# Will this change to a Trainium2 kernel pass its check?

The kernel runs 3 model parts in a row (vitl, musicgen, llama1b) on the 8 cores of one Trainium2 chip. It is written with Tile and Bass and kept as a source tree under src/, which a build step joins into one file. The check builds it, runs it in the instruction-level simulator with the race detector on, and compares the outputs with a reference. The source before the change passes.

## The change

~~~diff
--- a/src/llama1b/down.py
+++ b/src/llama1b/down.py
@@ -6,9 +6,10 @@
 def run(k):
     nc, w, (sliced, mm, out) = k.nc, k.stream.w[L + "w_down"], k.s_heads[:3]
     ps = k.banks.f(6)[:ROWS, :OUT]
+    pid = nc.sync.partition_id()
     done = {(sliced, 16): whole(k.uT, k.uSlice), (mm, 1): whole(*k.hidAll, *w.pieces, k.ident), (out, 1): whole(k.lown, k.banks.t[6])}
     with k.tc.tile_critical(name="llama_down", done=done):
-        nc.sync.dma_start(out=k.uSlice[:], in_=k.uT[:, bass.ds(k.pid * 2, 2), :]).then_inc(sliced, 16)
+        nc.sync.dma_start(out=k.uSlice[:], in_=k.uT[:, bass.ds(pid * 2, 2), :]).then_inc(sliced, 16)
         nc.tensor.wait_ge(sliced, 16)
         for b in range(2):
             nc.tensor.matmul(ps[:, b * P : (b + 1) * P], k.uSlice[:, b, :], k.ident[:], start=b == 0, stop=False, skip_group_check=True)
--- a/src/musicgen/blocks.py
+++ b/src/musicgen/blocks.py
@@ -1,4 +1,4 @@
-from src.common import exchange, heads, mlp, outproj, selfattn
+from src.common import exchange, heads, mlp, outproj, rows_out, selfattn
 from src.common.dims import ACT, OWN, P
 from src.common.order import whole
 from src.musicgen.config import L
@@ -13,8 +13,9 @@
             k.nc.gpsimd.tensor_copy(out, k.hAll[kt // 4][:, :, kt % 4, :]).then_inc(moved, 1)
 def attention(k):
     lhs = lambda kt, t: k.hT[kt][:, t * P : (t + 1) * P]
+    spread(k)
+    rows_out.send(k, 0)
     with exchange.opened(k, [k.mixR[:]]) as cc:
-        spread(k)
         heads.project(k, L, common_blocks.hT_all(k), lhs, [*k.hAll, *k.hT], None, 14)
         selfattn.attend(k, L, True)
         common_blocks.scatter_mix(k, cc)
--- a/src/musicgen/source.py
+++ b/src/musicgen/source.py
@@ -26,6 +26,6 @@
         one.then_inc(mm, 1)
         nc.vector.wait_ge(mm, 1)
         nc.vector.tensor_copy(k.ckvOwn[:], both).then_inc(out, 1)
-    with exchange.opened(k, [exchange.flat(k.ckv)]) as cc:
+    with exchange.opened(k, [exchange.flat(k.ckv)], stream="rows") as cc:
         exchange.gather(cc, 0, exchange.flat(k.ckv), exchange.flat(k.ckvOwn))
 
--- a/src/schedule.py
+++ b/src/schedule.py
@@ -40,7 +40,7 @@
     vectors.load(k, vectors.FIRST, k.nc.scalar)
     consts.build(k)
     load(weights.START)
-    vectors.load(k, vectors.REST, k.nc.sync)
+    vectors.load(k, vectors.REST, k.nc.gpsimd)
     inputs.run(k)
     load(weights.VITL_OUT, (k.go, 2))
     load(weights.VITL_FEED_FORWARD, (k.go, 3))
@@ -51,21 +51,19 @@
 def vitl_layer(k):
     vitl.attention(k)
     vectors.turn(k, vectors.REST, 4)
+    source.run(k)
     vitl.output(k)
     vitl.feed_forward(k)
-    source.run(k)
     with vitl.opened_h(k) as cc:
         finish.run(k)
         vitl.gather_h(k, cc)
     k.stream.load(weights.MUSICGEN_HEADS, (k.go, 5))
 def musicgen_layer(k):
     musicgen.attention(k)
-    rows_out.send(k, 0)
     k.stream.load(weights.MUSICGEN_OUT[:1], (k.go, 6))
     rows_out.store(k, 0)
     k.stream.load(weights.MUSICGEN_OUT[1:])
     musicgen.output(k)
-    k.stream.load(weights.CROSS)
     cross.queries(k)
     k.stream.load(weights.MUSICGEN_FEED_FORWARD, (k.go, 7))
     cross.attend(k)
--- a/src/vitl/inputs.py
+++ b/src/vitl/inputs.py
@@ -10,12 +10,12 @@
             k.nc.scalar.dma_start(out=k.xs[t][:], in_=k.ins[L + "x"][t * P : (t + 1) * P, :]).then_inc(came[t], 16)
         k.nc.scalar.preload_act_table_set(rownorm.TABLE)
 def run(k):
-    nc = k.nc
+    pool = k.nc.gpsimd
     own, rows, mem = k.sems("inputs", "own rows mem")
-    k.pid = nc.sync.partition_id()
+    pid = pool.partition_id()
     with k.tc.tile_critical(name="vitl_inputs", done={(own, 16): whole(k.own), (rows, 32): whole(k.bias_rows), (mem, 16): whole(k.mem)}):
-        nc.sync.dma_start(out=k.own[:], in_=k.ins[L + "x"][bass.ds(k.pid * OWN, OWN), :]).then_inc(own, 16)
+        pool.dma_start(out=k.mem[:], in_=k.ins["musicgen_mem"][:, :]).then_inc(mem, 16)
+        pool.dma_start(out=k.own[:], in_=k.ins[L + "x"][bass.ds(pid * OWN, OWN), :]).then_inc(own, 16)
         for i, name in enumerate(("b_o", "b_down")):
-            nc.sync.dma_start(out=k.bias_rows[32 * i : 32 * i + 1, :], in_=k.ins[L + name].rearrange("(a f) -> a f", a=1)).then_inc(rows, 16)
-        nc.sync.dma_start(out=k.mem[:], in_=k.ins["musicgen_mem"][:, :]).then_inc(mem, 16)
+            pool.dma_start(out=k.bias_rows[32 * i : 32 * i + 1, :], in_=k.ins[L + name].rearrange("(a f) -> a f", a=1)).then_inc(rows, 16)
 
--- a/src/weights.py
+++ b/src/weights.py
@@ -5,12 +5,11 @@
 def named(layer, *entries):
     return tuple((layer + name, *rest) for name, *rest in entries)
 FIRST = named(VITL, *HEADS)
-START = named(VITL, OUT, *FEED_FORWARD) + named(MUSICGEN, ("w_ck", 1), ("w_cv", 1), *HEADS)
+START = named(VITL, OUT) + named(MUSICGEN, ("w_ck", 1), ("w_cv", 1)) + named(VITL, *FEED_FORWARD) + named(MUSICGEN, *HEADS)
 VITL_OUT = named(MUSICGEN, (*OUT, 0, 6))
 VITL_FEED_FORWARD = named(MUSICGEN, (*OUT, 6, 8), ("w_cq", 8))
 VITL_FINISH = named(MUSICGEN, ("w_co", 8, 0, 6))
 MUSICGEN_HEADS = named(MUSICGEN, ("w_co", 8, 6, 8), *FEED_FORWARD) + named(LLAMA, ("w_gate", 16, 0, 6))
 MUSICGEN_OUT = named(LLAMA, ("w_gate", 16, 6, 16), ("w_up", 16))
-CROSS = named(LLAMA, ("w_down", 8, 0, 3))
-MUSICGEN_FEED_FORWARD = named(LLAMA, ("w_down", 8, 3, 8))
+MUSICGEN_FEED_FORWARD = named(LLAMA, ("w_down", 8))
 
~~~

## Review

The change moves loads between queues, moves source.run, rows_out.send and spread, and drops k.pid. In which order does src/schedule.py run the layers, and which semaphore gates do its loads carry?

~~~text
$ cat -n src/schedule.py | sed -n '1,80p'
1	from src import weights
2	from src.common import consts, heads, mlp, outproj, rownorm, rows_out, selfattn, vectors
3	from src.common.stream import Stream
4	from src.llama1b import down, gate_up
5	from src.llama1b import plan as llama_plan
6	from src.llama1b import rows as llama_rows
7	from src.musicgen import blocks as musicgen
8	from src.musicgen import cross
9	from src.musicgen import plan as musicgen_plan
10	from src.musicgen import source
11	from src.vitl import blocks as vitl
12	from src.vitl import finish, inputs, norm_in
13	from src.vitl import plan as vitl_plan
14	def place(k):
15	    k.col, k.cols, k.vec_rows = {}, [], {}
16	    vitl_plan.place(k)
17	    rownorm.place(k)
18	    heads.place(k)
19	    selfattn.place(k)
20	    outproj.place(k)
21	    mlp.place(k)
22	    norm_in.place(k)
23	    finish.place(k)
24	    musicgen_plan.place(k)
25	    llama_plan.place(k)
26	    rows_out.place(k)
27	    k.stream = Stream(k)
28	    (k.go,) = k.sems("stream", "go")
29	def run(k):
30	    place(k)
31	    with k.tc.manual_schedule():
32	        start(k)
33	        vitl_layer(k)
34	        musicgen_layer(k)
35	        llama_layer(k)
36	def start(k):
37	    load = k.stream.load
38	    inputs.positions(k)
39	    load(weights.FIRST, (k.s_x[1], 16))
40	    vectors.load(k, vectors.FIRST, k.nc.scalar)
41	    consts.build(k)
42	    load(weights.START)
43	    vectors.load(k, vectors.REST, k.nc.sync)
44	    inputs.run(k)
45	    load(weights.VITL_OUT, (k.go, 2))
46	    load(weights.VITL_FEED_FORWARD, (k.go, 3))
47	    load(weights.VITL_FINISH, (k.go, 4))
48	    norm_in.run(k)
49	    vectors.turn(k, vectors.FIRST, 0)
50	    norm_in.gains(k)
51	def vitl_layer(k):
52	    vitl.attention(k)
53	    vectors.turn(k, vectors.REST, 4)
54	    vitl.output(k)
55	    vitl.feed_forward(k)
56	    source.run(k)
57	    with vitl.opened_h(k) as cc:
58	        finish.run(k)
59	        vitl.gather_h(k, cc)
60	    k.stream.load(weights.MUSICGEN_HEADS, (k.go, 5))
61	def musicgen_layer(k):
62	    musicgen.attention(k)
63	    rows_out.send(k, 0)
64	    k.stream.load(weights.MUSICGEN_OUT[:1], (k.go, 6))
65	    rows_out.store(k, 0)
66	    k.stream.load(weights.MUSICGEN_OUT[1:])
67	    musicgen.output(k)
68	    k.stream.load(weights.CROSS)
69	    cross.queries(k)
70	    k.stream.load(weights.MUSICGEN_FEED_FORWARD, (k.go, 7))
71	    cross.attend(k)
72	    musicgen.cross_output(k)
73	    musicgen.feed_forward(k)
74	def llama_layer(k):
75	    with llama_rows.opened(k) as cc:
76	        llama_rows.run(k)
77	        llama_rows.send(k, cc)
78	    rows_out.send(k, 1)
79	    rows_out.store(k, 1)
80	    with gate_up.opened(k) as cc:
~~~

src/schedule.py lines 36-73 showed the order: source.run after vitl.feed_forward, rows_out.send after musicgen.attention, and loads gated by k.go 2 to 7. How does src/common/stream.py issue loads and place pieces?

~~~text
$ cat -n src/common/stream.py | sed -n '1,40p'
1	from src.common.arena import RING
2	from src.common.dims import P
3	from src.common.order import whole
4	SLOTS = 8
5	RUN = 512
6	class Weight:
7	    def __init__(self, step):
8	        self.step, self.pieces = step, []
9	    def at(self, kt):
10	        return self.pieces[kt // self.step][:, kt % self.step, :]
11	class Stream:
12	    def __init__(self, k):
13	        self.k, self.at, self.n, self.w = k, 0, 0, {}
14	        self.sem = k.sems("stream", " ".join(f"s{i}" for i in range(SLOTS)))
15	    def load(self, plan, hold=None):
16	        nc, done, count = self.k.nc, {}, [0] * SLOTS
17	        with self.k.tc.tile_critical(name="stream", done=done):
18	            if hold is not None:
19	                nc.sync.wait_ge(*hold)
20	            for name, pieces, *some in plan:
21	                src = self.k.ins[name]
22	                kts, cols = src.shape[0] // P, src.shape[1]
23	                view = src.rearrange("(a p) c -> p a c", p=P)
24	                step = kts // pieces
25	                w = self.w.setdefault(name, Weight(step))
26	                for i in range(*some or (0, pieces)):
27	                    size = step * cols * 2
28	                    if self.at + size > RING:
29	                        self.at = 0
30	                    t = self.k.arena.place(f"{name}_{i}", [P, step, cols], offset=self.k.arena.ring + self.at)
31	                    self.at += size
32	                    s = self.n % SLOTS
33	                    if count[s]:
34	                        nc.sync.wait_ge(self.sem[s], 16 * count[s])
35	                    run = dict(max_dma_last_dim=RUN) if step == 1 else {}
36	                    nc.sync.dma_start(out=t[:], in_=view[:, i * step : (i + 1) * step, :], **run).then_inc(self.sem[s], 16)
37	                    count[s] += 1
38	                    done[(self.sem[s], 16 * count[s])] = whole(t)
39	                    self.n += 1
40	                    w.pieces.append(t)
~~~

Stream.load puts its hold wait and pieces on nc.sync, rotates eight semaphores, restarts count at zero per block, and wraps at RING (lines 15-40). Which engines, banks and tiles does source.run use, which must now sit between vitl.attention and vitl.output?

~~~text
$ cat -n src/musicgen/source.py | sed -n '1,30p'
1	from src.common import exchange
2	from src.common.dims import P
3	from src.common.order import whole
4	from src.musicgen.config import L
5	from src.musicgen.plan import MT
6	def run(k):
7	    nc, w = k.nc, k.stream.w
8	    turned, copied, mm, out = k.s_mlp[:4]
9	    ps = k.banks.h(5)[:, : MT * P].rearrange("p (k r) -> p k r", k=MT)
10	    both = k.banks.f(6)[:, : 2 * P].rearrange("p (i c) -> p i c", i=2)
11	    done = {(turned, 1): whole(k.mem, k.ident), (copied, 1): whole(k.banks.t[5])}
12	    done |= {(mm, 1): whole(k.memT, *w[L + "w_ck"].pieces, *w[L + "w_cv"].pieces), (out, 1): whole(k.ckvOwn, k.banks.t[6])}
13	    with k.tc.tile_critical(name="source", done=done):
14	        for kt in range(MT):
15	            one = nc.tensor.transpose(ps[:, kt, :], k.mem[:, kt * P : (kt + 1) * P], k.ident[:])
16	        one.then_inc(turned, 1)
17	        nc.vector.wait_ge(turned, 1)
18	        nc.vector.tensor_copy(k.memT[:], ps).then_inc(copied, 1)
19	        nc.tensor.wait_ge(copied, 1)
20	        for i, name in enumerate(("w_ck", "w_cv")):
21	            for kt in range(MT):
22	                a, b = w[L + name].at(kt), k.memT[:, kt, :]
23	                if i:
24	                    a, b = b, a
25	                one = nc.tensor.matmul(both[:, i, :], a, b, start=kt == 0, stop=kt == MT - 1)
26	        one.then_inc(mm, 1)
27	        nc.vector.wait_ge(mm, 1)
28	        nc.vector.tensor_copy(k.ckvOwn[:], both).then_inc(out, 1)
29	    with exchange.opened(k, [exchange.flat(k.ckv)]) as cc:
30	        exchange.gather(cc, 0, exchange.flat(k.ckv), exchange.flat(k.ckvOwn))
~~~

source.run uses banks 5 and 6, k.s_mlp[:4] and k.ckvOwn (source.py 8-28). Its last lines rest on the collective object from exchange.opened. What do gather and scatter do with the collective?

~~~text
$ cat -n src/common/exchange.py | sed -n '1,12p'
1	from src.common.dims import CORES
2	GROUP = [list(range(CORES))]
3	def opened(k, outs, stream=None):
4	    return k.tc.collective(replica_groups=GROUP, shared_outs=outs, sems=len(outs), stream=stream)
5	def gather(cc, i, every, mine, pattern="R p f -> S p R f"):
6	    inc = cc.remote_dma_broadcast_einops(every, mine, remote_sem=cc.sems[i], repeat=pattern)
7	    cc.wait_inc(cc.sems[i], inc, acquire=[every])
8	def scatter(cc, i, got, mine, pattern="R p S f -> S p R f"):
9	    inc = cc.remote_dma_broadcast_einops(got, mine, remote_sem=cc.sems[i], rearrange=pattern)
10	    cc.wait_inc(cc.sems[i], inc, acquire=[got])
11	def flat(t):
12	    return t[:].rearrange("p r k t -> p r (k t)") if len(t.shape) == 4 else t[:].rearrange("p k t -> p (k t)")
~~~

The change gives source.py's collective stream="rows" in place of the default None. Which lines in lib/concourse/tile.py define collective and treat its stream?

~~~text
$ grep -rnE 'def collective\(|named stream|stream: |in_turn|SETS_IN_TURN|entry barrier' lib/concourse/tile.py
(library or docs, not printed)
~~~

The grep gave lib/concourse/tile.py line 2266 as the start of collective. What does collective do there with stream and shared_outs?

~~~text
$ cat -n lib/concourse/tile.py | sed -n '2266,2340p'
(library or docs, not printed)
~~~

Lines 2266-2336 showed that collective hands shared_outs and stream on to _collective_alloc, but not the ordering or slot reuse. What rules follow for streams and the ring of semaphores at lines 2337-2415?

~~~text
$ cat -n lib/concourse/tile.py | sed -n '2337,2416p'
(library or docs, not printed)
~~~

Lines 2337-2382 ask for alternate_barrier_sems=True where the transfers in a collective's body leave some pair of cores in a group untied; source's gather is a broadcast in the one group of 8 cores. Hazards to settle: ring offsets after the START reorder, banks 5-6, barrier counts, Pool queue order. Moving source.run ahead of output may put memT, ckvOwn or ckv over live tiles. Where are all tiles placed?

~~~text
$ grep -rnE 'place\(.*(\[|shape)|ar\.(big|mid|wide)' src
src/vitl/plan.py:4:    k.xs = [ar.place(f"xs{t}", [P, D], offset=ar.big + 2 * D * t) for t in range(3)]
src/vitl/plan.py:5:    k.hT = [ar.place(f"hT{kt}", [P, TOK], offset=ar.big + 6144 + 768 * kt) for kt in range(KT)]
src/vitl/plan.py:6:    k.vst6, k.vst2, k.vroot = ar.place("vst6", [P, 3, 2, 6], F32), ar.place("vst2", [P, 3, 2], F32), ar.place("vroot", [P, 3], F32)
src/vitl/plan.py:7:    k.own = ar.place("own", [OWN, D], offset=ar.wide + 5120)
src/vitl/plan.py:8:    k.bias_rows = ar.place("bias_rows", [33, D])
src/vitl/plan.py:9:    k.b_q8 = ar.place("b_q8", [P, 1], F32)
src/vitl/plan.py:10:    k.hAll = [ar.place(f"hAll{c}", [P, 8, KT // 2, OWN]) for c in range(2)]
src/vitl/plan.py:11:    k.mixR = ar.place("mixR", [P, 8, OWN])
src/musicgen/plan.py:5:    at = ar.wide
src/musicgen/plan.py:6:    k.mem, k.memT = ar.place("mem", [P, MT * P], offset=at), ar.place("memT", [P, MT, P], offset=at + 1536)
src/musicgen/plan.py:7:    k.ckvOwn = ar.place("ckvOwn", [P, 2, P], offset=at + 3072)
src/musicgen/plan.py:8:    k.ckv = ar.place("ckv", [P, 8, 2, P])
src/musicgen/plan.py:9:    at = ar.mid
src/musicgen/plan.py:10:    k.cp, k.cpT = ar.place("cp", [P, 8, P], offset=at), ar.place("cpT", [P, 8, P], offset=at + 2048)
src/musicgen/plan.py:11:    k.cq, k.cmix = ar.place("cq", [P, KT, PAD], offset=at + 4096), ar.place("cmix", [P, KT, PAD], offset=at + 5120)
src/musicgen/plan.py:12:    k.clow, k.ctotal = ar.place("clow", [P, 8], F32), ar.place("ctotal", [P, 8], F32)
src/common/selfattn.py:8:    k.prob = [ar.place(f"prob{i}", [P, TOK], offset=at + 2304 + 768 * i) for i in range(3)]
src/common/selfattn.py:9:    k.probT = ar.place("probT", [P, 2, TILES, TOK], offset=at + 4608)
src/common/selfattn.py:10:    k.mixT = ar.place("mixT", [P, TOK], offset=at + 9216)
src/common/selfattn.py:11:    k.low, k.total = ar.place("low", [P, UNITS], F32), ar.place("total", [P, UNITS], F32)
src/common/arena.py:12:    def place(self, name, shape, dtype=BF16, offset=None):
src/common/stream.py:30:                    t = self.k.arena.place(f"{name}_{i}", [P, step, cols], offset=self.k.arena.ring + self.at)
src/common/mlp.py:9:    k.sig = [ar.place(f"sig{i}", [P, TOK], F32, offset=ar.mid + 1536 * i) for i in range(2)]
src/common/mlp.py:10:    k.hidT = ar.place("hidT", [P, HT, TOK], offset=ar.mid + 3072)
src/common/mlp.py:11:    k.part = [ar.place(f"part{g}", [P, 8, 2 * OWN], offset=ar.big + 1536 * g) for g in range(PIECES)]
src/common/mlp.py:12:    k.parts = [ar.place(f"parts{g}", [P, 8, 2 * OWN], offset=ar.big + 6144 + 1536 * g) for g in range(PIECES)]
src/common/consts.py:8:    k.ident, k.causal, k.ones = (ar.place(n, [P, P]) for n in ("ident", "causal", "ones"))
src/common/consts.py:9:    k.minus_half, k.eps, k.ones32 = ar.place("minus_half", [P, 1], F32), ar.place("eps", [P, 1], F32), ar.place("ones32", [P, P], F32)
src/common/consts.py:10:    k.zeros = ar.place("zeros", [P, HALF])
src/common/vectors.py:11:    rows = k.arena.place("rows_" + tag, [total, P], offset=k.arena.wide + 4096 + 256 * len(k.cols))
src/common/vectors.py:12:    cols = k.arena.place("cols_" + tag, [P, total + 4], F32)
src/common/heads.py:7:    k.qT, k.kT = ar.place("qT", [P, TOK], offset=at), ar.place("kT", [P, TOK], offset=at + 768)
src/common/heads.py:8:    k.v = ar.place("v", [P, TILES, P], offset=at + 1536)
src/common/rownorm.py:8:    k.st6, k.st2, k.root = ar.place("st6", [OWN, 2, 6], F32), ar.place("st2", [OWN, 3], F32), ar.place("root", [OWN, 1], F32)
src/common/rownorm.py:9:    k.hn = [ar.place(f"hn{c}", [OWN, HALF]) for c in range(2)]
src/common/rownorm.py:10:    k.hi, k.lo = ar.place("hi", [OWN, D]), ar.place("lo", [OWN, D])
src/common/rownorm.py:11:    k.hTmp = ar.place("hTmp", [P, KT, OWN])
src/common/rownorm.py:12:    k.hOwn = [ar.place(f"hOwn{c}", [P, KT // 2, OWN]) for c in range(2)]
src/llama1b/plan.py:5:    k.uOwn = [ar.place(f"uOwn{c}", [P, KT // 2, MINE]) for c in range(2)]
src/llama1b/plan.py:6:    at = ar.mid
(55 lines in all)
~~~

Which lines use k.mem, memT, ckv, own, bias_rows or k.pid, and so bound their lifetimes?

~~~text
$ grep -rnE 'k\.mem\b|memT|ckv|k\.own\b|bias_rows|k\.pid|vec_rows|k\.cols\b' src
src/vitl/norm_in.py:41:    done[(even, 4)] += whole(k.cols[0])
src/vitl/norm_in.py:42:    done[(odd, 4)] += whole(k.cols[0])
src/vitl/inputs.py:15:    k.pid = nc.sync.partition_id()
src/vitl/inputs.py:16:    with k.tc.tile_critical(name="vitl_inputs", done={(own, 16): whole(k.own), (rows, 32): whole(k.bias_rows), (mem, 16): whole(k.mem)}):
src/vitl/inputs.py:17:        nc.sync.dma_start(out=k.own[:], in_=k.ins[L + "x"][bass.ds(k.pid * OWN, OWN), :]).then_inc(own, 16)
src/vitl/inputs.py:19:            nc.sync.dma_start(out=k.bias_rows[32 * i : 32 * i + 1, :], in_=k.ins[L + name].rearrange("(a f) -> a f", a=1)).then_inc(rows, 16)
src/vitl/inputs.py:20:        nc.sync.dma_start(out=k.mem[:], in_=k.ins["musicgen_mem"][:, :]).then_inc(mem, 16)
src/vitl/plan.py:7:    k.own = ar.place("own", [OWN, D], offset=ar.wide + 5120)
src/vitl/plan.py:8:    k.bias_rows = ar.place("bias_rows", [33, D])
src/vitl/finish.py:9:    done = {(k.s_fold, 2): whole(*k.parts, k.bias_rows, k.ones, k.lo)}
src/vitl/finish.py:10:    done |= rownorm.norm_done(k, turned, k.cols[1]) | rownorm.pair_done(k, False)
src/vitl/finish.py:15:        fold.rows(k, y, [k.hi, k.lo], k.bias_rows[32:33, :], k.s_fold, (4, 12))
src/vitl/blocks.py:20:    with k.tc.tile_critical(name="vitl_bias", done={(scaled, 1): whole(k.b_q8, k.cols[0])}):
src/vitl/blocks.py:24:        heads.project(k, L, lambda kt: k.hT[kt][:], lhs, [*k.hT, k.b_q8, k.cols[0]], (k.b_q8[:], vec(k, L + "b_k")))
src/vitl/blocks.py:25:        selfattn.attend(k, L, False, vec(k, L + "b_v"), k.cols[:1])
src/vitl/blocks.py:30:        outproj.run(k, L + "out", w, lhs, [k.mixR, k.own, k.bias_rows], [k.own], k.bias_rows[0:1, :], L + "g_m", L + "b_m", True, (6, 14), True, ACT.Sigmoid)
src/musicgen/cross.py:51:                one = nc.tensor.matmul(mix[g // 2][head[e], m % 4, :], k.ckv[:, m, 1, head[e]], k.cpT[:, m, 64 * e : 64 * e + OWN], start=True, stop=True)
src/musicgen/cross.py:58:    done |= {(turn, GROUPS): whole(k.cp) + warm.spun(k), (even, GROUPS): whole(*k.banks.t[4:6]), (mixed, 2): whole(k.cpT, k.ckv)}
src/musicgen/cross.py:64:                    one = nc.tensor.matmul(s[g][head[e], m % 2, :], k.cq[head[e], m, :], k.ckv[head[e], m, 0, :], start=True, stop=True)
src/musicgen/source.py:11:    done = {(turned, 1): whole(k.mem, k.ident), (copied, 1): whole(k.banks.t[5])}
src/musicgen/source.py:12:    done |= {(mm, 1): whole(k.memT, *w[L + "w_ck"].pieces, *w[L + "w_cv"].pieces), (out, 1): whole(k.ckvOwn, k.banks.t[6])}
src/musicgen/source.py:15:            one = nc.tensor.transpose(ps[:, kt, :], k.mem[:, kt * P : (kt + 1) * P], k.ident[:])
src/musicgen/source.py:18:        nc.vector.tensor_copy(k.memT[:], ps).then_inc(copied, 1)
src/musicgen/source.py:22:                a, b = w[L + name].at(kt), k.memT[:, kt, :]
src/musicgen/source.py:28:        nc.vector.tensor_copy(k.ckvOwn[:], both).then_inc(out, 1)
src/musicgen/source.py:29:    with exchange.opened(k, [exchange.flat(k.ckv)]) as cc:
src/musicgen/source.py:30:        exchange.gather(cc, 0, exchange.flat(k.ckv), exchange.flat(k.ckvOwn))
src/musicgen/plan.py:6:    k.mem, k.memT = ar.place("mem", [P, MT * P], offset=at), ar.place("memT", [P, MT, P], offset=at + 1536)
src/musicgen/plan.py:7:    k.ckvOwn = ar.place("ckvOwn", [P, 2, P], offset=at + 3072)
src/musicgen/plan.py:8:    k.ckv = ar.place("ckv", [P, 8, 2, P])
src/schedule.py:15:    k.col, k.cols, k.vec_rows = {}, [], {}
src/common/mlp.py:23:        done[(hid, HT)] += whole(*k.sig, k.cols[1])
src/common/vectors.py:11:    rows = k.arena.place("rows_" + tag, [total, P], offset=k.arena.wide + 4096 + 256 * len(k.cols))
src/common/vectors.py:13:    k.cols.append(cols)
src/common/vectors.py:15:    k.vec_rows[tag] = rows, cols, total, turned, copied
src/common/vectors.py:23:    nc, (rows, cols, total, turned, copied) = k.nc, k.vec_rows[group[0][0]]
src/common/outproj.py:10:    done |= rownorm.norm_done(k, turned, k.cols[1])
src/llama1b/down.py:11:        nc.sync.dma_start(out=k.uSlice[:], in_=k.uT[:, bass.ds(k.pid * 2, 2), :]).then_inc(sliced, 16)
src/llama1b/gate_up.py:15:    done = {(gain, 2 * KT): whole(k.cols[1]), (square, 2): [], (total, 2): whole(k.usq, k.ones, k.ones32, k.diag), (mean, 2): whole(*k.banks.t[2:4]), (root, 2): whole(k.minus_half, k.ident)}
~~~

vitl.attention, with selfattn, now precedes source.run, with vectors.turn between them. Which banks does selfattn hold at its end, and does its done list release banks 5 and 6 before source writes?

~~~text
$ cat -n src/common/selfattn.py | sed -n '1,80p'
1	from src.common import warm
2	from src.common.dims import ACT, ALU, AXIS_X, F32, P, TOK
3	from src.common.order import whole
4	TILES = TOK // P
5	UNITS = 2 * TILES
6	def place(k):
7	    ar, at = k.arena, k.arena.mid
8	    k.prob = [ar.place(f"prob{i}", [P, TOK], offset=at + 2304 + 768 * i) for i in range(3)]
9	    k.probT = ar.place("probT", [P, 2, TILES, TOK], offset=at + 4608)
10	    k.mixT = ar.place("mixT", [P, TOK], offset=at + 9216)
11	    k.low, k.total = ar.place("low", [P, UNITS], F32), ar.place("total", [P, UNITS], F32)
12	    k.s_attend = k.sems("attend", "score low exp total norm turn even odd mix out")
13	def attend(k, layer, causal, bias=None, reads=()):
14	    nc = k.nc
15	    score, low, exp, total, norm, turn, even, odd, mixed, out = k.s_attend
16	    keys = lambda u: (u // 2 + 1) * P if causal else TOK
17	    head = lambda u: slice(64 * (u % 2), 64 * (u % 2) + 64)
18	    s = lambda u: k.banks.f(u % 4)[:, : keys(u)]
19	    p = lambda u: k.prob[u % 3][:, : keys(u)]
20	    column = lambda t, u: t[:, u : u + 1]
21	    turned = lambda u: k.banks.h(4 + u % 2)[:, : keys(u)].rearrange("p (r q) -> p r q", q=P)
22	    queries = lambda t: slice(t * P, (t + 1) * P)
23	    mix = lambda t: k.banks.f((6, 2, 3)[t])[:, :P]
24	    def scores(u):
25	        if u >= 4:
26	            nc.tensor.wait_ge(exp, u - 3)
27	        one = nc.tensor.matmul(s(u), k.qT[head(u), queries(u // 2)], k.kT[head(u), : keys(u)], start=True, stop=not causal)
28	        if causal:
29	            one = nc.tensor.matmul(s(u)[:, keys(u) - P :], k.ident[:], k.causal[:], start=False, stop=True)
30	        one.then_inc(score, 1)
31	    def lowest(u):
32	        nc.vector.wait_ge(score, u + 1)
33	        nc.vector.tensor_reduce(column(k.low, u), s(u), AXIS_X, ALU.max, negate=True).then_inc(low, 1)
34	    def exponents(u):
35	        nc.scalar.wait_ge(low, u + 1)
36	        if u >= 3:
37	            nc.scalar.wait_ge(turn, u - 2)
38	        nc.scalar.activation(p(u), s(u), ACT.Exp, bias=column(k.low, u), accum_out=column(k.total, u)).then_inc(exp, 1)
39	    def normed(u):
40	        nc.vector.wait_ge(exp, u + 1)
41	        nc.vector.reciprocal(column(k.total, u), column(k.total, u)).then_inc(total, 1)
42	        nc.vector.wait_ge(total, u + 1)
43	        nc.vector.tensor_scalar(p(u), p(u), column(k.total, u), None, ALU.mult).then_inc(norm, 1)
44	    def turns(u):
45	        nc.tensor.wait_ge(norm, u + 1)
46	        if u >= 2:
47	            nc.tensor.wait_ge(odd if u % 2 else even, u // 2)
48	        for r in range(keys(u) // P):
49	            one = nc.tensor.transpose(turned(u)[:, r, :], p(u)[:, r * P : (r + 1) * P], k.ident[:])
50	        one.then_inc(turn, 1)
51	    def evacuate(u):
52	        dst = k.probT[:, u % 2, : keys(u) // P, queries(u // 2)]
53	        if u % 2:
54	            nc.scalar.wait_ge(turn, u + 1)
55	            nc.scalar.copy(dst, turned(u)).then_inc(odd, 1)
56	        else:
57	            nc.vector.wait_ge(turn, u + 1)
58	            nc.vector.tensor_copy(dst, turned(u)).then_inc(even, 1)
59	    def mixes(t):
60	        nc.tensor.wait_ge(even, t + 1)
61	        nc.tensor.wait_ge(odd, t + 1)
62	        last = t if causal else TILES - 1
63	        for e in range(2):
64	            for r in range(last + 1):
65	                one = nc.tensor.matmul(mix(t)[head(e), :], k.v[:, r, head(e)], k.probT[:, e, r, queries(t)], start=r == 0, stop=r == last)
66	        one.then_inc(mixed, 1)
67	    def mix_out(t):
68	        nc.vector.wait_ge(mixed, t + 1)
69	        if bias is not None:
70	            nc.vector.tensor_scalar(k.mixT[:, queries(t)], mix(t), bias, None, ALU.add).then_inc(out, 1)
71	        else:
72	            nc.vector.tensor_copy(k.mixT[:, queries(t)], mix(t)).then_inc(out, 1)
73	    done = {(score, UNITS): whole(k.qT, k.kT), (low, UNITS): [], (exp, UNITS): whole(k.low, *k.banks.t[:2]), (total, UNITS): []}
74	    done |= {(norm, UNITS): whole(k.total), (turn, UNITS): whole(*k.prob, *([k.causal] if causal else [])), (mixed, TILES): whole(k.probT, k.v) + warm.spun(k)}
75	    done |= {(even, TILES): whole(k.banks.t[4]), (odd, TILES): whole(k.banks.t[5])}
76	    done |= {(out, TILES): whole(k.mixT, *k.banks.t[2:4], k.banks.t[6], *reads)}
77	    with k.tc.tile_critical(name=layer + "attend", done=done):
78	        for u in range(4):
79	            scores(u)
80	        for u in range(UNITS):
~~~

The listings showed mem, memT, ckvOwn, rows_ and own apart in the wide area, ckv on its own offset, k.pid in inputs and down only; attend frees banks 4-6. Pool order and streams are still open. Collective slots form one ring that both streams share, and Tile notes turns and tokens. Which lines of lib/concourse/tile.py are on a slot that passes between tokens, or on another stream?

~~~text
$ grep -rnE '_note_turns|_taking_of|def manual_schedule|_collective_token|COLLECTIVE_SLOTS|def take_collective_slots|issue_order_token|other stream|another stream' lib/concourse/tile.py
(library or docs, not printed)
~~~

The listing pointed to tile.py line 749, a docstring line on collectives in another stream. What does that passage say, and could it apply to source's gather?

~~~text
$ cat -n lib/concourse/tile.py | sed -n '736,800p'
(library or docs, not printed)
~~~

Lines 736-782 hold the wait_inc docstring; source's wait_inc, called in exchange.gather, stands inside its own collective's block (source.py 29-30). Dynamic loads on Pool stay open. Does the check agree that nothing breaks?

## Verdict

1. Ring: START loads the same pieces in another order. Stream.load (stream.py 26-40) places them in trace order, waits before a slot's second use within a block, and ties each piece to its count. source, vitl.output, vitl.feed_forward and musicgen.attention read them before MUSICGEN_OUT is traced. Merging w_down keeps its order and puts its first three pieces, which CROSS loaded without a gate, under go 7 as well; the go increments were not read.
2. source.run moves ahead of output. mem, memT and ckvOwn lie at wide+0, 1536 and 3072; the vector rows start at 4096 and own at 5120. ckv has its own offset. attend's done list (selfattn.py 73-76) releases banks 4, 5 and 6. source leaves banks 0 and 1 alone.
3. Stream rows: source's gather is a broadcast in the one group of 8 cores, and its wait_inc stands inside its own collective's block.
4. Pool loads keep their semaphores and totals (own 16, rows 32, mem 16); k.pid has no reader left. A register offset on Pool was not closed by a read line; it weighs most, and likely holds.

Forecast: passes.

## The check

~~~text
tile_stack_vitl_musicgen_llama1b.py: 36 modules, 1127 lines
Relative error of output 0 in the simulator: 3.893e-03
Relative error of output 1 in the simulator: 6.054e-03
Relative error of output 2 in the simulator: 7.048e-03
1 passed
~~~

## What the pass rests on

The check passed with relative errors 3.893e-03, 6.054e-03 and 7.048e-03, so Pool's register offset held in this run. A candidate for removal is the (mem, 16) wait that source needs. Does docs/ say how tile_critical uses done, and whether DMAs of one queue complete in order?

~~~text
$ grep -rnE 'done=|same queue|complete (in|out of) order|in-order completion|queue.*FIFO|FIFO.*queue' docs
(library or docs, not printed)
~~~

Which lines of lib/concourse/tile.py define tile_critical and check its done list against the accesses?

~~~text
$ grep -rnE 'def tile_critical|done: |done\b.*(assert|must|refus|every|each)' lib/concourse/tile.py
(nothing)
~~~

The docs grep pointed to 02-tile.md lines 118-160: done values count from a section's entry, and the DMA page names the full increment as the order. What rules do those lines set for a tile listed under a different count?

~~~text
$ cat -n docs/trainium-docs/programming-models/02-tile.md | sed -n '116,164p'
(library or docs, not printed)
~~~

Lines 137-162 showed that Tile makes later code that depends on what the body does with a tile named in done= wait for the count beside that tile (for all of them, if several name it), and that a semaphore may stand there with no tiles. The docs grep also pointed to docs/trainium-docs/engines/05-dma-engines.md line 131 on ordering. Can a later load's completion cover an earlier one there?

~~~text
$ cat -n docs/trainium-docs/engines/05-dma-engines.md | sed -n '127,140p'
(library or docs, not printed)
~~~

Line 131 is on the ordering of the HWDGE queues of SP and ACT; whether the completion of own could cover a mem load issued before it on Pool's queue stays open. Does the check fail once k.mem waits on own's count and its load stands behind own's?

source.run now reads k.mem ahead of vitl.output, and the Pool queue now loads it. The entry (mem, 16): whole(k.mem) in inputs.py makes the PE transposes of source wait for that load. The patch lists k.mem under (own, 16) instead and issues the mem load behind the own load, so that the completion of own cannot stand for it. The transposes then wait for another load's count, and nothing that was read orders the DMA write of k.mem ahead of their reads: likely a data race.

~~~diff
--- a/src/vitl/inputs.py
+++ b/src/vitl/inputs.py
@@ -13,9 +13,9 @@
     pool = k.nc.gpsimd
     own, rows, mem = k.sems("inputs", "own rows mem")
     pid = pool.partition_id()
-    with k.tc.tile_critical(name="vitl_inputs", done={(own, 16): whole(k.own), (rows, 32): whole(k.bias_rows), (mem, 16): whole(k.mem)}):
+    with k.tc.tile_critical(name="vitl_inputs", done={(own, 16): whole(k.own, k.mem), (rows, 32): whole(k.bias_rows), (mem, 16): []}):
+        pool.dma_start(out=k.own[:], in_=k.ins[L + "x"][bass.ds(pid * OWN, OWN), :]).then_inc(own, 16)
         pool.dma_start(out=k.mem[:], in_=k.ins["musicgen_mem"][:, :]).then_inc(mem, 16)
-        pool.dma_start(out=k.own[:], in_=k.ins[L + "x"][bass.ds(pid * OWN, OWN), :]).then_inc(own, 16)
         for i, name in enumerate(("b_o", "b_down")):
             pool.dma_start(out=k.bias_rows[32 * i : 32 * i + 1, :], in_=k.ins[L + name].rearrange("(a f) -> a f", a=1)).then_inc(rows, 16)
 
~~~

The build should succeed, and the run should stop with the race detector's RaceCondition on mem, between the Pool queue's DMA write and a PE transpose of source.run.

~~~text
tile_stack_vitl_musicgen_llama1b.py: 36 modules, 1127 lines
E   concourse.bass_interp.WorkerRaceCondition: Worker process crashed during simulation: 1 (exit code 1), 2 (exit code 1), 3 (exit code 1), 4 (exit code 1), 5 (exit code 1), 6 (exit code 1), 7 (exit code 1), 8 (exit code 1)
E   Worker 1 raised bass_rust.RaceCondition: Single-core race (core 0)
E   READ(timed_kernel/mem_145) without proper synchronization with prior op WRITE(timed_kernel/mem_145) that updates inputs_mem to 16, but this READ only waited on inputs_mem >= 0. The prior op is SDMA packets on SWDGE queue 0 (qPoolDynamic) engines 0,1,2,3,4,5,6,7,8,9,10,11,12,13,14,15 (#11 on engine 0).
E   Prior Instruction I-329 :  PL DMACopy out=[dt.bfloat16@timed_kernel/mem_145_set:[[768, 128], [1, 768]]] in=[dt.bfloat16@musicgen_mem_set:[[768, 128], [1, 768]]] queue=qPoolDynamic mode=Copy oob_is_err=True cce_op=AluOpType.bypass single_packet=False ant_dge_precooked=False  update:S[inputs_mem]+=16 layer=timed_kernel
E   Current Instruction I-755 :  PE Matmult wait:S[attend_odd]>=3 out=[dt.bfloat16@bank5_set:[[1024, 128], [1, 128]]] in=[dt.bfloat16@timed_kernel/ident_211_set:[[128, 128], [1, 128]], dt.bfloat16@timed_kernel/mem_145_set:[[768, 128], [1, 128]]] start_tensor_calc=True stop_tensor_calc=True is_transpose=True tile_size=(128, 128) tile_position=(0, 0)  layer=timed_kernel
E   Prior WRITE AP: PhysicalAccessPattern(ap=[[768, 128], [1, 768]], offset=0, dtype=dt.bfloat16, dynamic_ap_info=None, memref='timed_kernel/mem_145', memsetref='timed_kernel/mem_145_set', shape_register=None, bass_ap=None)
E   Current READ AP: PhysicalAccessPattern(ap=[[768, 128], [1, 128]], offset=0, dtype=dt.bfloat16, dynamic_ap_info=None, memref='timed_kernel/mem_145', memsetref='timed_kernel/mem_145_set', shape_register=None, bass_ap=None)
E   Shadow view of prior WRITE:104
E   Shadow view of current READ:304
E   Prior Instruction Traceback:
E     File "test_sim_stack_vitl_musicgen_llama1b.py", line 1161, in test_tile_stack_vitl_musicgen_llama1b
E       _rtest()
E     File "test_sim_stack_vitl_musicgen_llama1b.py", line 867, in test_tile_stack_vitl_musicgen_llama1b
E       _ret = tile_stack_vitl_musicgen_llama1b_kernel(tc, ins, outs)
E     File "src/main.py:16, in tile_stack_vitl_musicgen_llama1b_kernel
E       schedule__run(common_context__Kernel(tc, ins, outs))
E     File "src/schedule.py:32, in schedule__run
E       schedule__start(k)
E     File "src/schedule.py:44, in schedule__start
E       vitl_inputs__run(k)
E     File "src/vitl/inputs.py:18, in vitl_inputs__run
E       pool.dma_start(out=k.mem[:], in_=k.ins["musicgen_mem"][:, :]).then_inc(mem, 16)
E   Current Instruction Traceback:
E     File "test_sim_stack_vitl_musicgen_llama1b.py", line 1161, in test_tile_stack_vitl_musicgen_llama1b
E       _rtest()
E     File "test_sim_stack_vitl_musicgen_llama1b.py", line 867, in test_tile_stack_vitl_musicgen_llama1b
E       _ret = tile_stack_vitl_musicgen_llama1b_kernel(tc, ins, outs)
E     File "src/main.py:16, in tile_stack_vitl_musicgen_llama1b_kernel
E       schedule__run(common_context__Kernel(tc, ins, outs))
E     File "src/schedule.py:33, in schedule__run
E       schedule__vitl_layer(k)
E     File "src/schedule.py:54, in schedule__vitl_layer
E       musicgen_source__run(k)
E     File "src/musicgen/source.py:15, in musicgen_source__run
E       one = nc.tensor.transpose(ps[:, kt, :], k.mem[:, kt * common_dims__P : (kt + 1) * common_dims__P], k.ident[:])
E   caused by RuntimeError: in instruction I-755: OpDebugInfo(OpDebugInfoData { op_name: None, tensorizer_id: None, filename: Some("tile_stack_vitl_musicgen_llama1b.py"), lineno: Some(911), bass_funcname: Some("musicgen_source__run"), kernel_name: Some("test_tile_stack_vitl_musicgen_llama1b:timed_kernel"), 
E   (The other workers' errors are in this exception's `raised`, and on stderr.)
1 failed
~~~

## Why

In the changed kernel, src/vitl/inputs.py loads k.mem on the Pool queue, and that load raises inputs_mem by 16. The done entry (mem, 16): whole(k.mem) ties the transposes in src/musicgen/source.py line 15 to that count; this version passed. The try listed k.mem under (own, 16) and also issued its load behind own's. Worker 1 reported a RaceCondition on mem: of inputs_mem, the PE read had waited only for >= 0. These two edits of the one failing run were not tried apart, and the stream, bank, ring and rows_out moves were not isolated. In these runs, the transposes of k.mem held where k.mem was listed under the count that its own load raises, and raced where it was listed under own's count with its load issued behind own's.

Read before the verdict: src/schedule.py:1-80, src/common/stream.py:1-40, src/musicgen/source.py:1-30, src/common/exchange.py:1-12, lib/concourse/tile.py:2266-2340, lib/concourse/tile.py:2337-2416, src/common/selfattn.py:1-80, lib/concourse/tile.py:736-800.
